# Will this change to a Trainium2 kernel pass its check?

The kernel runs 3 model parts in a row (stable3, qwenmoe, mobilellm) on the 8 cores of one Trainium2 chip. It is written with Tile and Bass and kept as a source tree under src/, which a build step joins into one file. The check builds it, runs it in the instruction-level simulator with the race detector on, and compares the outputs with a reference. The source before the change passes.

## The change

~~~diff
--- a/src/common/consts.py
+++ b/src/common/consts.py
@@ -1,34 +1,34 @@
 import numpy as np
-WIDTHS = {"ident": 128, "eighth": 96, "same32": 128, "ones": 128, "fold12": 32, "fold6": 128, "spread4": 128,
-          "lift": 128, "own6": 6, "rows18": 108}
+MAIN = {"ident": 128, "same32": 128, "lift": 128, "fold12": 32, "own6": 6}
+SMALL = {"fold6": 128, "rows18": 108, "spread4": 128}
+MADE = {"ones": 128, "eighth": 96}
 AT, WIDTH = {}, 0
-for _name, _w in WIDTHS.items():
-    AT[_name] = WIDTH
+for _name, _w in (MAIN | SMALL | MADE).items():
+    AT[_name] = (WIDTH, _w)
     WIDTH += _w
+MAIN_W, SMALL_W = sum(MAIN.values()), sum(SMALL.values())
 PLACE = 138
-def table():
-    p = np.arange(128)[:, None]
-    q = np.arange(128)[None, :]
-    t = {"ident": p == q}
-    t["eighth"] = (p == q) * 0.125
-    t["same32"] = (p % 32 == q % 32) & (p % 32 < 12)
-    t["ones"] = p >= 0 * q
-    t["fold12"] = (p // 48 * 6 + p % 6 == q) & (p < 96)
-    t["fold6"] = (p % 6 == q % 32) & (p < 48)
-    t["spread4"] = p == q // 32
+def tables():
+    p, q = np.arange(128)[:, None], np.arange(128)[None, :]
     up = (p // 64 == q // 64) & (p % 64 == q % 64 - 32)
     down = (p // 64 == q // 64) & (p % 64 == q % 64 + 32)
-    t["lift"] = up * 1.0 - down * 1.0
-    t["own6"] = p // 18 == q
-    t["rows18"] = (p % 6 == q // 18) & (p < 48)
-    cols = [np.broadcast_to(t[n], (128, 128))[:, :w] for n, w in WIDTHS.items()]
-    c = np.arange(PLACE)[None, :]
-    r = p % 32
-    for n in range(4):
-        cols.append((p // 32 == n) & (r < 12) & (c == 42 + r // 6 * 48 + r % 6))
-    return np.ascontiguousarray(np.concatenate(cols, axis=1).astype(np.float32))
+    t = {
+        "ident": p == q,
+        "same32": (p % 32 == q % 32) & (p % 32 < 12),
+        "lift": up * 1.0 - down * 1.0,
+        "fold12": (p // 48 * 6 + p % 6 == q) & (p < 96),
+        "own6": p // 18 == q,
+        "fold6": p % 6 == q % 32,
+        "rows18": p % 6 == q // 18,
+        "spread4": p == q // 32,
+    }
+    main = np.concatenate([t[n][:, :w] for n, w in MAIN.items()], axis=1)
+    small = np.concatenate([t[n][:48, :w] for n, w in SMALL.items()], axis=1)
+    r, c = np.arange(12)[:, None], np.arange(PLACE)[None, :]
+    place = c == 42 + r // 6 * 48 + r % 6
+    return [np.ascontiguousarray(a.astype(np.float32)) for a in (main, small, place)]
 def embed(kit):
-    kit.table = kit.nc.inline_tensor(table(), name="table")
-    kit.c32 = {n: kit.mem["tab32"][:, a:a + WIDTHS[n]] for n, a in AT.items()}
-    kit.c16 = {n: kit.mem["tab16"][:, a:a + WIDTHS[n]] for n, a in AT.items()}
+    kit.tables = [kit.nc.inline_tensor(t, name=f"table{i}") for i, t in enumerate(tables())]
+    kit.c32 = {n: kit.mem["tab32"][:, a:a + w] for n, (a, w) in AT.items()}
+    kit.c16 = {n: kit.mem["tab16"][:, a:a + w] for n, (a, w) in AT.items()}
 
--- a/src/common/vectors.py
+++ b/src/common/vectors.py
@@ -1,4 +1,4 @@
-from src.common.consts import WIDTH
+from src.common.consts import MAIN_W, SMALL_W
 from src.common.kit import ALU, ds
 from src.common.lines import section
 SPREAD, TURN, GATES = 0, 1, 2
@@ -6,6 +6,7 @@
     nc, ins, mem, small = kit.nc, kit.ins, kit.mem, kit.lines["small"]
     rows = mem["rows"]
     for dst, src in (
+        (mem["tab32"][:48, MAIN_W:MAIN_W + SMALL_W], kit.tables[1][:, :]),
         (rows[0:4, 0:512], ins["qwenmoe_g_m"].rearrange("(n f) -> n f", n=4)),
         (rows[0:1, 512:656], ins["mobilellm_g_a"].rearrange("(o f) -> o f", o=1)),
         (rows[0:1, 656:800], ins["mobilellm_g_m"].rearrange("(o f) -> o f", o=1)),
@@ -14,9 +15,15 @@
         (mem["gates_in"][:], ins["qwenmoe_gates"][:, :]),
     ):
         small.inc(nc.scalar.dma_start(out=dst, in_=src), 16)
+def made(kit):
+    nc, mem, pool = kit.nc, kit.mem, kit.lines["pool"]
+    for ap in (kit.c32["ones"], kit.c16["ones"]):
+        pool.inc(nc.gpsimd.memset(ap, 1.0))
+    pool.wait(nc.gpsimd, pool.inc(nc.gpsimd.memset(mem["place32"][:], 0.0)))
     core = nc.gpsimd.partition_id()
-    placed = kit.table[:, WIDTH:].rearrange("p (n c) -> p n c", n=4)[:, :, ds(42 - core * 6, 96)]
-    kit.lines["place"].inc(nc.gpsimd.dma_start(out=mem["place32"][:], in_=placed), 16)
+    for n in range(4):
+        op = nc.gpsimd.dma_start(out=mem["place32"][32 * n:32 * n + 12, n, :], in_=kit.tables[2][:, ds(42 - core * 6, 96)])
+        kit.lines["place"].inc(op, 16)
 def spread(kit):
     nc, mem, lines = kit.nc, kit.mem, kit.lines
     pe, act, dve, pool = (lines[n] for n in ("pe", "act", "dve", "pool"))
@@ -50,7 +57,7 @@
         dve.inc(nc.vector.tensor_tensor(out=mem["turn"][:], in0=parts[:, 0], in1=parts[:, 1], op=ALU.add))
         pe.wait(nc.scalar, third)
         act.inc(nc.scalar.copy(out=mem["gates"][:].rearrange("p e t -> p (e t)"), in_=bank[GATES][:, 0:288]))
-        lines["place"].wait(nc.scalar, 16)
+        lines["place"].wait(nc.scalar, lines["place"].total)
         act.inc(nc.scalar.copy(out=mem["place"][:], in_=mem["place32"][:]))
         for line in (act, dve):
             for name in ("rows", "gates_in", "gain2", "turn", "turn_parts", "ga", "gm", "gates", "place", "place32", "tab16", "tab32"):
--- a/src/stable3/layer.py
+++ b/src/stable3/layer.py
@@ -1,20 +1,21 @@
 from src.common import vectors
-from src.common.consts import WIDTH
+from src.common.consts import MAIN_W
 from src.common.lines import section
 from src.stable3 import down, gate_up, norm
 def run(kit, upto):
     nc, mem, lines = kit.nc, kit.mem, kit.lines
     with section(kit, "stable3") as sec:
         kit.x_ready = lines["xin"].inc(nc.sync.dma_start(out=mem["x_all"][:], in_=kit.ins["stable3_x"][:, :]), 16)
-        lines["tab"].inc(nc.sync.dma_start(out=mem["tab32"][:], in_=kit.table[:, 0:WIDTH]), 16)
+        lines["tab"].inc(nc.sync.dma_start(out=mem["tab32"][:, 0:MAIN_W], in_=kit.tables[0][:, :]), 16)
         for i, name in enumerate(("stable3_g_m", "stable3_b_m")):
             src = kit.ins[name].rearrange("(c f) -> c f", c=5)
             lines["vin"].inc(nc.scalar.dma_start(out=mem["vec_in"][5 * i:5 * i + 5, :], in_=src), 16)
         pool = lines["pool"]
         pool.wait(nc.gpsimd, pool.inc(nc.gpsimd.memset(mem["minus_half"][:], -0.5)))
         kit.stream.issue("st_down3")
+        vectors.load(kit)
         std = norm.stats(kit)
-        vectors.load(kit)
+        vectors.made(kit)
         for name in ("out0", "out1", "out1b", "out2"):
             sec.ends(pool, pool.inc(nc.gpsimd.memset(mem[name][:], 0.0)), mem[name])
         vec = norm.gains(kit)
@@ -32,5 +33,7 @@
                 sec.ends(line, line.total, mem.bank[b])
         for name in ("rows", "gates_in"):
             sec.ends(lines["small"], lines["small"].total, mem[name])
-        sec.ends(lines["place"], 16, mem["place32"])
+        for name in ("tab16", "tab32", "place32"):
+            sec.ends(pool, pool.total, mem[name])
+        sec.ends(lines["place"], lines["place"].total, mem["place32"])
 
--- a/src/stable3/norm.py
+++ b/src/stable3/norm.py
@@ -1,3 +1,4 @@
+from src.common.consts import MAIN_W, SMALL_W
 from src.common.flip import flip
 from src.common.kit import ACT, ALU
 from src.common.rms import inv_root
@@ -7,13 +8,19 @@
     pe, act, dve = kit.lines["pe"], kit.lines["act"], kit.lines["dve"]
     kit.lines["tab"].wait(nc.scalar, 16)
     kit.lines["vin"].wait(nc.tensor, 32)
-    act.wait(nc.tensor, act.inc(nc.scalar.copy(out=mem["tab16"][:], in_=mem["tab32"][:])))
+    act.inc(nc.scalar.copy(out=mem["tab16"][:, 0:MAIN_W], in_=mem["tab32"][:, 0:MAIN_W]))
+    made = act.inc(nc.scalar.mul(kit.c16["eighth"], kit.c32["ident"][:, 0:96], 0.125))
+    act.wait(nc.tensor, made)
     op, ps = flip(kit, VEC, [mem["vec_in"][:, j:512:J] for j in range(J)], 10)
     pe.wait(nc.scalar, pe.inc(op))
     for v in range(2):
         src = ps[:, 0:40].rearrange("p (j v c) -> p v c j", j=J, v=2)[:, v]
         op = nc.scalar.copy(out=mem["vec1f"][:, v, :].rearrange("p (c j) -> p c j", j=J), in_=src)
-    return act.inc(op)
+    ready = act.inc(op)
+    kit.lines["small"].wait(nc.scalar, kit.lines["small"].total)
+    small = slice(MAIN_W, MAIN_W + SMALL_W)
+    act.inc(nc.scalar.copy(out=mem["tab16"][:48, small], in_=mem["tab32"][:48, small]))
+    return ready
 def stats(kit):
     nc, dve = kit.nc, kit.lines["dve"]
     x, st = kit.mem["x_all"], kit.mem["stat"]
~~~

## Review

The change splits one constant table into three tables, loaded by six DMAs, and on-chip fills. Which lines of src/ name the constants c32, c16, tab16, tab32, place32 and kit.table?

~~~text
$ grep -rnE 'c32|c16|tab16|tab32|place32|kit\.table|WIDTH|"place"' src
src/qwenmoe/down.py:16:        along(kit, [mem.bank[banks[i]][:96, at:at + width]], mem["place"][:, n, :], [mem["y0"][:, src:src + width]], i not in seen, False)
src/qwenmoe/layer.py:22:        ends(sec, shown, *(mem[t] for t in ("ht2", "silu2", "tmp2", "hid2", "gates", "part2", "place", "y0", "gain2", "tab16")), *mem.bank)
src/qwenmoe/layer.py:29:        tensors = [mem["hid2"], *(mem.bank[b] for b in DOWN_B)] + [mem["place"], mem["y0"]] * (0 in some)
src/qwenmoe/head.py:16:            mm = fold(kit, mem.bank[b], kit.c16["fold12"][:96, :], parts, 256)
src/qwenmoe/head.py:22:        summed = pe.inc(nc.tensor.matmul(mem.bank[SUM][:, 0:1], lhsT=kit.c32["same32"], rhs=st[:, 40:41], start=True, stop=True))
src/qwenmoe/head.py:35:        ends(sec, shown, *(mem[t] for t in ("got1", "sq2", "stat", "y0", "h2", "h2t", "tab16", "tab32", "gain2", "minus_half")),
src/stable3/down.py:7:        along(kit, [mem.bank[b][:96, :]], kit.c16["eighth"][:96, 0:96], [mem["x_all"][:, 512 * n:512 * n + 512]], True, False)
src/stable3/norm.py:10:    act.wait(nc.tensor, act.inc(nc.scalar.copy(out=mem["tab16"][:], in_=mem["tab32"][:])))
src/stable3/layer.py:2:from src.common.consts import WIDTH
src/stable3/layer.py:9:        lines["tab"].inc(nc.sync.dma_start(out=mem["tab32"][:], in_=kit.table[:, 0:WIDTH]), 16)
src/stable3/layer.py:29:            for name in ("x_all", "stat", "z1", "ht1", "silu1", "hid1", "part1", "tab16", "tab32", "vec_in", "vec1f", "minus_half"):
src/stable3/layer.py:35:        sec.ends(lines["place"], 16, mem["place32"])
src/stable3/rest.py:17:        along(kit, [ps], kit.c16["eighth"][:96, 0:96], [mem["x_all"][:, MAIN:]], True, False)
src/stable3/rest.py:23:        ends(sec, shown, mem["x_all"], mem["hid1"], mem["tab16"], mem["gain2"], mem["part_o"], mem.bank[0], mem.bank[BANK])
src/mobilellm/queries.py:9:    gq, qk, sel = mem["gq"], mem["qk"], kit.c16["fold6"][:48, 0:32]
src/mobilellm/queries.py:15:    nc.tensor.matmul(mem.bank[SS][:32, 0:1], lhsT=kit.c32["fold6"][:48, 0:32], rhs=squares, start=True, stop=True)
src/mobilellm/queries.py:16:    summed = pe.inc(nc.tensor.matmul(mem.bank[SS][:108, 1:2], lhsT=kit.c32["rows18"][:48, :], rhs=squares, start=True, stop=True))
src/mobilellm/mlp.py:13:    total = pe.inc(nc.tensor.matmul(mem.bank[SUM][:48, 0:1], lhsT=mem["ss_all"][:], rhs=kit.c32["ones"][:8, 0:1], start=True, stop=True))
src/mobilellm/mlp.py:17:    return dve.inc(nc.vector.tensor_scalar(out=mem["rdiag"][:], in0=kit.c32["ident"][:48, 0:48], scalar1=st[:48, 51:52], scalar2=None, op0=ALU.mult))
src/mobilellm/mlp.py:29:            spread = kit.lines["pe"].inc(nc.tensor.matmul(mem.bank[SCALE][:, 0:48], lhsT=kit.c32["ones"][:48, :], rhs=mem["rdiag"][:],
src/mobilellm/mlp.py:59:        names = ("h4a", "h4b", "ss_all", "stat", "minus_half", "rdiag", "r4", "gate4", "up4", "silu4", "hid4", "part4", "gain2", "tab16", "tab32")
src/mobilellm/project.py:13:                                  rhs=kit.c16["ident"][:48, 0:48], start=r == 0, stop=r == 7)
src/mobilellm/project.py:34:                mms = along(kit, [mem.bank[SQ][:48, 0:1]], mem["sq3"][:rows, i, :], [kit.c32["ones"][:rows, 0:1]], i == 0, i == 1)
src/mobilellm/project.py:56:        ends(sec, shown, *(mem[t] for t in ("gotf", "xt", "xg", "sq3", "pq", "ga", "gain2", "tab16", "tab32")),
src/mobilellm/finish.py:8:            nc.tensor.matmul(mem.bank[SUM][:48, first:first + rows], lhsT=mem["x2"][:rows, i, :], rhs=kit.c32["ident"][:rows, 0:rows],
src/mobilellm/finish.py:11:            mm = nc.tensor.matmul(mem.bank[SUM][:48, 0:144], lhsT=kit.c16["ident"][:48, 0:48], rhs=mem["got4"][:, r, :], start=False, stop=r == 7,
src/mobilellm/finish.py:15:        for name in ("got4", "x2", "y2", "tab16", "tab32"):
src/mobilellm/attend.py:40:        names = ("gq", "stat", "qk", "v_new", "qt", "turn", "sparse", "kt", "p", "pb", "pt", "dg", "pn", "mt", "gain2", "tab16", "tab32", "minus_half")
src/mobilellm/softmax.py:31:    diag = dve.inc(nc.vector.tensor_scalar(out=mem["dg"][:], in0=kit.c16["ident"][:108, 0:108], scalar1=p[:, NEW:NEW + 1], scalar2=st[:108, 52:53],
src/mobilellm/softmax.py:40:    spread = pe.inc(nc.tensor.matmul(mem.bank[PN][:SEQ, 0:108], lhsT=kit.c16["own6"][:108, :], rhs=mem["dg"][:], start=True, stop=True))
src/mobilellm/out.py:31:            mm = nc.tensor.matmul(mem.bank[SUM][0:1, 0:48], lhsT=kit.c32["ones"][:rows, 0:1], rhs=sq[:rows, i, :], start=i == 0, stop=i == 1)
src/mobilellm/out.py:34:        for name in ("mt_all", "xt", "x2", "pay", "sq4", "gm", "ss_row", "tab32"):
src/mobilellm/keys.py:20:                                                 kit.c16["ident"][:96, 0:96], tile_position=(0, 64 * g))
src/mobilellm/keys.py:30:        ends(sec, shown, mem["kt"], mem["tab16"], *(mem.bank[b] for b in KEY_FLIP))
src/schedule.py:25:    kit.lines = {name: Line(tc, name) for name in ("xin", "tab", "vin", "small", "place", "pe", "act", "dve", "pool")}
src/common/flip.py:8:        op = kit.nc.tensor.transpose(ps[:cols, at:at + width], view, kit.c16["ident"][:rows, 0:width])
src/common/warm.py:3:        kit.nc.tensor.matmul(kit.mem.bank[bank][:], lhsT=kit.c16["ident"], rhs=kit.mem["gain2"][:], start=True, stop=True)
src/common/outputs.py:8:        mm = fold(kit, ps, kit.c16["fold12"][:96, :], [mem[got][:, first + width * n:first + width * n + width] for n in range(blocks)], width)
src/common/outputs.py:10:        ends(sec, shown, mem[name], mem[got], mem["tab16"], ps)
src/common/arena.py:2:from src.common.consts import WIDTH
(63 lines in all)
~~~

The list stopped at 40 of 63 lines, but it shows readers of ident and fold6 in both table copies, of rows18 and ones in c32 and of eighth in c16, and that src/common/arena.py imports WIDTH. Where are tab16, tab32, place32 and place placed, and which tensors share their bytes?

~~~text
$ cat -n src/common/arena.py | sed -n '1,80p'
1	from contextlib import ExitStack
2	from src.common.consts import WIDTH
3	from src.common.kit import BF16, F32
4	FIXED = {
5	    "tab32": ([128, WIDTH], F32), "tab16": ([128, WIDTH], BF16), "place": ([128, 4, 96], BF16), "minus_half": ([128, 12], F32),
6	    "stat": ([128, 64], F32), "x_all": ([96, 2560], BF16), "vec_in": ([10, 512], BF16), "rows": ([4, 864], BF16), "gates_in": ([96, 3], BF16), "vec1f": ([128, 2, 20], F32),
7	    "hid1": ([128, 7, 96], BF16), "y0": ([128, 512], BF16), "gain2": ([128, 512], BF16), "gates": ([128, 3, 96], F32),
8	    "hid2": ([128, 12, 96], BF16), "part2": ([96, 2048], BF16), "part_o": ([96, 512], BF16),
9	    "got2": ([96, 2048], BF16), "got_o": ([96, 512], BF16), "y1a": ([96, 384], BF16), "y1b": ([64, 448], BF16), "y0r": ([32, 512], BF16),
10	    "xt": ([128, 2, 48], BF16), "xg": ([128, 2, 48], BF16), "sq3": ([128, 2, 48], F32), "ga": ([128, 2], F32), "turn": ([128, 128], BF16),
11	    "gm": ([128, 2], F32), "qk": ([128, 384], BF16), "v_new": ([32, 384], BF16), "qt": ([128, 3, 4, 6], BF16),
12	    "p": ([108, 193], F32), "pb": ([108, 193], BF16), "pt": ([96, 2, 108], BF16), "dg": ([108, 108], BF16), "pn": ([6, 108], BF16),
13	    "mt": ([128, 9, 6], BF16), "mt_all": ([128, 8, 54], BF16), "x2": ([128, 2, 48], F32), "sq4": ([128, 2, 48], F32), "pay": ([128, 2, 48], BF16),
14	    "ss_row": ([1, 48], F32), "ss_all": ([8, 48], F32), "h4a": ([128, 8, 48], BF16), "h4b": ([128, 48], BF16), "rdiag": ([48, 48], F32),
15	    "r4": ([128, 48], F32), "gate4": ([128, 144], F32), "up4": ([128, 144], F32), "silu4": ([128, 144], F32), "hid4": ([128, 3, 48], BF16),
16	    "part4": ([48, 1152], BF16), "got4": ([48, 8, 144], BF16), "y2": ([48, 144], BF16), "out2": ([48, 1152], BF16),
17	    "got1": ([96, 2048], BF16), "ht2": ([128, 8, 192], BF16), "gotf": ([48, 8, 144], BF16), "gq": ([48, 1922], BF16),
18	    "out0": ([96, 2560], BF16), "out1": ([96, 1152], BF16), "out1b": ([96, 896], BF16),
19	}
20	ZONES = {
21	    "low": {
22	        "z1": (0, [96, 2560], BF16), "ht1": (5120, [128, 20, 96], BF16), "silu1": (8960, [128, 672], F32), "part1": (11648, [96, 2048], BF16),
23	        "kt": (0, [128, 18, 194], BF16), "sparse": (7008, [128, 18 * 134], BF16), "pq": (11840, [48, 1922], BF16), 
24	    },
25	    "high": {
26	        "h2": (0, [128, 512], BF16), "h2t": (1024, [128, 16, 12], BF16), "turn_parts": (1408, [128, 2, 128], F32), "sq2": (2432, [128, 512], F32),
27	        "place32": (4480, [128, 4, 96], F32),
28	        "silu2": (0, [128, 2, 288], F32), "tmp2": (2304, [128, 288], F32),
29	    },
30	}
31	RING = 112 * 1024
32	def size_of(shape, dtype):
33	    n = 4 if dtype == F32 else 2
34	    for d in shape[1:]:
35	        n *= d
36	    return -(-n // 32) * 32
37	class Arena:
38	    def __init__(self, nc):
39	        self.nc, self.stack, self.t = nc, ExitStack(), {}
40	        self.start = -(-nc.sbuf_base // 32) * 32
41	        at = 0
42	        for name, (shape, dtype) in FIXED.items():
43	            self.put(name, shape, dtype, at)
44	            at += size_of(shape, dtype)
45	        for uses in ZONES.values():
46	            for name, (offset, shape, dtype) in uses.items():
47	                self.put(name, shape, dtype, at + offset)
48	            at += max(offset + size_of(shape, dtype) for offset, shape, dtype in uses.values())
49	        self.ring_at = at
50	        self.total = at + RING
51	        self.fence = self.stack.enter_context(nc.sbuf_tensor("arena", [128, self.total // 2], BF16))
52	        self.bank = [self.stack.enter_context(nc.psum_tensor(f"bank{i}", [128, 512], F32)) for i in range(8)]
53	    def put(self, name, shape, dtype, at):
54	        self.t[name] = self.nc.alloc_sbuf_tensor_at(name, shape, dtype, offset=self.start + at)
55	        return self.t[name]
56	    def __getitem__(self, name):
57	        return self.t[name]
~~~

The first grep printed no line of src/common/vectors.py. What does the whole file hold, with its waits and readers of the tables?

~~~text
$ cat -n src/common/vectors.py | sed -n '1,70p'
1	from src.common.consts import WIDTH
2	from src.common.kit import ALU, ds
3	from src.common.lines import section
4	SPREAD, TURN, GATES = 0, 1, 2
5	def load(kit):
6	    nc, ins, mem, small = kit.nc, kit.ins, kit.mem, kit.lines["small"]
7	    rows = mem["rows"]
8	    for dst, src in (
9	        (rows[0:4, 0:512], ins["qwenmoe_g_m"].rearrange("(n f) -> n f", n=4)),
10	        (rows[0:1, 512:656], ins["mobilellm_g_a"].rearrange("(o f) -> o f", o=1)),
11	        (rows[0:1, 656:800], ins["mobilellm_g_m"].rearrange("(o f) -> o f", o=1)),
12	        (rows[0:1, 800:832], ins["mobilellm_cos"][:, :]),
13	        (rows[0:1, 832:864], ins["mobilellm_sin"][:, :]),
14	        (mem["gates_in"][:], ins["qwenmoe_gates"][:, :]),
15	    ):
16	        small.inc(nc.scalar.dma_start(out=dst, in_=src), 16)
17	    core = nc.gpsimd.partition_id()
18	    placed = kit.table[:, WIDTH:].rearrange("p (n c) -> p n c", n=4)[:, :, ds(42 - core * 6, 96)]
19	    kit.lines["place"].inc(nc.gpsimd.dma_start(out=mem["place32"][:], in_=placed), 16)
20	def spread(kit):
21	    nc, mem, lines = kit.nc, kit.mem, kit.lines
22	    pe, act, dve, pool = (lines[n] for n in ("pe", "act", "dve", "pool"))
23	    rows, c16, c32, bank = mem["rows"], kit.c16, kit.c32, mem.bank
24	    with section(kit, "vectors") as sec:
25	        lines["small"].wait(nc.tensor, lines["small"].total)
26	        first = pe.inc(nc.tensor.matmul(bank[SPREAD][:], lhsT=c16["spread4"][:4, :], rhs=rows[0:4, 0:512], start=True, stop=True))
27	        one = c16["ident"][0:1, 0:1]
28	        for v in range(2):
29	            for i, (at, n) in enumerate(((0, 128), (128, 16))):
30	                at += 512 + 144 * v
31	                nc.tensor.matmul(bank[TURN][:n, 64 + 2 * v + i:65 + 2 * v + i], lhsT=rows[0:1, at:at + n], rhs=one, start=True, stop=True)
32	        second = pe.inc(nc.tensor.matmul(bank[TURN][:, 0:64], lhsT=c16["ones"][0:1, :], rhs=rows[0:1, 800:864], start=True, stop=True))
33	        for e in range(3):
34	            mm = nc.tensor.matmul(bank[GATES][:, 96 * e:96 * e + 96], lhsT=mem["gates_in"][:, e:e + 1].broadcast_to([96, 128]),
35	                                  rhs=c16["ident"][:96, 0:96], start=True, stop=True)
36	        third = pe.inc(mm)
37	        pe.wait(nc.scalar, first)
38	        act.inc(nc.scalar.copy(out=mem["gain2"][:], in_=bank[SPREAD][:]))
39	        pe.wait(nc.vector, second)
40	        parts = mem["turn_parts"]
41	        for k, name in enumerate(("ident", "lift")):
42	            angle = bank[TURN][:, 32 * k:32 * k + 32].rearrange("p (o f) -> p o f", o=1).broadcast_to([128, 4, 32])
43	            made = nc.vector.tensor_tensor(out=parts[:, k].rearrange("p (n f) -> p n f", n=4), in0=c32[name].rearrange("p (n f) -> p n f", n=4),
44	                                           in1=angle, op=ALU.mult)
45	        made = dve.inc(made)
46	        for v, name in enumerate(("ga", "gm")):
47	            for i, n in enumerate((128, 16)):
48	                nc.vector.tensor_copy(out=mem[name][:n, i:i + 1], in_=bank[TURN][:n, 64 + 2 * v + i:65 + 2 * v + i])
49	        dve.wait(nc.vector, made)
50	        dve.inc(nc.vector.tensor_tensor(out=mem["turn"][:], in0=parts[:, 0], in1=parts[:, 1], op=ALU.add))
51	        pe.wait(nc.scalar, third)
52	        act.inc(nc.scalar.copy(out=mem["gates"][:].rearrange("p e t -> p (e t)"), in_=bank[GATES][:, 0:288]))
53	        lines["place"].wait(nc.scalar, 16)
54	        act.inc(nc.scalar.copy(out=mem["place"][:], in_=mem["place32"][:]))
55	        for line in (act, dve):
56	            for name in ("rows", "gates_in", "gain2", "turn", "turn_parts", "ga", "gm", "gates", "place", "place32", "tab16", "tab32"):
57	                sec.ends(line, line.total, mem[name])
58	            for b in (SPREAD, TURN, GATES):
59	                sec.ends(line, line.total, bank[b])
~~~

place32 starts at 4480 in zone high and sq2 ends at 2432 + 128*0 + 512*4 = 4480, so they touch without overlap; silu2 and tmp2 lie lower. In spread the tensor engine waits for line small before reading spread4 and ones. Hazards: unordered reads of tab16 small columns and of ones; waits met by other increments; place32 order; stuck queues. Where is spread called in the layer?

~~~text
$ cat -n src/stable3/layer.py | sed -n '1,40p'
1	from src.common import vectors
2	from src.common.consts import WIDTH
3	from src.common.lines import section
4	from src.stable3 import down, gate_up, norm
5	def run(kit, upto):
6	    nc, mem, lines = kit.nc, kit.mem, kit.lines
7	    with section(kit, "stable3") as sec:
8	        kit.x_ready = lines["xin"].inc(nc.sync.dma_start(out=mem["x_all"][:], in_=kit.ins["stable3_x"][:, :]), 16)
9	        lines["tab"].inc(nc.sync.dma_start(out=mem["tab32"][:], in_=kit.table[:, 0:WIDTH]), 16)
10	        for i, name in enumerate(("stable3_g_m", "stable3_b_m")):
11	            src = kit.ins[name].rearrange("(c f) -> c f", c=5)
12	            lines["vin"].inc(nc.scalar.dma_start(out=mem["vec_in"][5 * i:5 * i + 5, :], in_=src), 16)
13	        pool = lines["pool"]
14	        pool.wait(nc.gpsimd, pool.inc(nc.gpsimd.memset(mem["minus_half"][:], -0.5)))
15	        kit.stream.issue("st_down3")
16	        std = norm.stats(kit)
17	        vectors.load(kit)
18	        for name in ("out0", "out1", "out1b", "out2"):
19	            sec.ends(pool, pool.inc(nc.gpsimd.memset(mem[name][:], 0.0)), mem[name])
20	        vec = norm.gains(kit)
21	        ready = norm.features(kit, std, vec)
22	        up_done = gate_up.matmuls(kit, ready)
23	        down.seed(kit)
24	        hid = gate_up.hidden(kit, up_done)
25	        done = down.matmuls(kit, hid)
26	        down.store(kit, done)
27	        kit.stream.issue(upto)
28	        for line in (lines["act"], lines["dve"]):
29	            for name in ("x_all", "stat", "z1", "ht1", "silu1", "hid1", "part1", "tab16", "tab32", "vec_in", "vec1f", "minus_half"):
30	                sec.ends(line, line.total, mem[name])
31	            for b in range(8):
32	                sec.ends(line, line.total, mem.bank[b])
33	        for name in ("rows", "gates_in"):
34	            sec.ends(lines["small"], lines["small"].total, mem[name])
35	        sec.ends(lines["place"], 16, mem["place32"])
~~~

The vectors file shows no act or pool wait on the tensor engine before lines 26 and 32. What order do norm.gains and the rest of src/stable3/norm.py set between the scalar and tensor engines?

~~~text
$ cat -n src/stable3/norm.py | sed -n '1,80p'
1	from src.common.flip import flip
2	from src.common.kit import ACT, ALU
3	from src.common.rms import inv_root
4	from src.stable3.config import CHUNKS, FLIP, J, VEC
5	def gains(kit):
6	    nc, mem = kit.nc, kit.mem
7	    pe, act, dve = kit.lines["pe"], kit.lines["act"], kit.lines["dve"]
8	    kit.lines["tab"].wait(nc.scalar, 16)
9	    kit.lines["vin"].wait(nc.tensor, 32)
10	    act.wait(nc.tensor, act.inc(nc.scalar.copy(out=mem["tab16"][:], in_=mem["tab32"][:])))
11	    op, ps = flip(kit, VEC, [mem["vec_in"][:, j:512:J] for j in range(J)], 10)
12	    pe.wait(nc.scalar, pe.inc(op))
13	    for v in range(2):
14	        src = ps[:, 0:40].rearrange("p (j v c) -> p v c j", j=J, v=2)[:, v]
15	        op = nc.scalar.copy(out=mem["vec1f"][:, v, :].rearrange("p (c j) -> p c j", j=J), in_=src)
16	    return act.inc(op)
17	def stats(kit):
18	    nc, dve = kit.nc, kit.lines["dve"]
19	    x, st = kit.mem["x_all"], kit.mem["stat"]
20	    kit.lines["xin"].wait(nc.vector, kit.x_ready)
21	    for c in range(CHUNKS):
22	        last = nc.vector.bn_stats(out=st[:96, 2 + 6 * c:8 + 6 * c], in_=x[:, 512 * c:512 * c + 512])
23	    dve.wait(nc.vector, dve.inc(last))
24	    done = dve.inc(nc.vector.bn_aggr(out=st[:96, 32:34], in_=st[:96, 2:32]))
25	    dve.wait(nc.vector, done)
26	    nc.vector.tensor_scalar(out=st[:96, 0:1], in0=st[:96, 32:33], scalar1=0.0, scalar2=None, op0=ALU.add)
27	    return inv_root(kit, st[:96, 1:2], st[:96, 33:34], st[:96, 34:35], 1)
28	def features(kit, std, vec_ready):
29	    nc, mem = kit.nc, kit.mem
30	    pe, dve, act = kit.lines["pe"], kit.lines["dve"], kit.lines["act"]
31	    x, z, st, ht, vec = mem["x_all"], mem["z1"], mem["stat"], mem["ht1"], mem["vec1f"]
32	    ready = []
33	    kit.lines["pool"].wait(nc.vector, std)
34	    zs = [dve.inc(nc.vector.tensor_scalar(out=z[:, 512 * c:512 * c + 512], in0=x[:, 512 * c:512 * c + 512], scalar1=st[:96, 0:1],
35	                                          scalar2=st[:96, 1:2], op0=ALU.subtract, op1=ALU.mult)) for c in range(CHUNKS)]
36	    for c in range(CHUNKS):
37	        dve.wait(nc.tensor, zs[c])
38	        if c == 4:
39	            ready[0][0].wait(nc.tensor, ready[0][1])
40	        op, ps = flip(kit, FLIP[c % 4], [z[:, 512 * c + j:512 * c + 512:J] for j in range(J)], 96)
41	        flipped = pe.inc(op)
42	        eng, line = ((nc.vector, dve), (nc.scalar, act))[c % 2]
43	        pe.wait(eng, flipped)
44	        if c < 2:
45	            act.wait(eng, vec_ready)
46	        for j in range(J):
47	            k = J * c + j
48	            src = ps[:, 96 * j:96 * j + 96]
49	            if line is dve:
50	                op = nc.vector.tensor_scalar(out=ht[:, k, :], in0=src, scalar1=vec[:, 0, k:k + 1], scalar2=vec[:, 1, k:k + 1],
51	                                             op0=ALU.mult, op1=ALU.add)
52	            else:
53	                op = nc.scalar.activation(out=ht[:, k, :], in_=src, func=ACT.Identity, scale=vec[:, 0, k:k + 1], bias=vec[:, 1, k:k + 1])
54	        ready.append((line, line.inc(op)))
55	    return ready
~~~

The order in spread hangs on what the lines mean. How do the line counters, wait, inc, total and the section ends work in src/common/lines.py?

~~~text
$ cat -n src/common/lines.py | sed -n '1,80p'
1	from contextlib import contextmanager
2	class Line:
3	    def __init__(self, tc, name):
4	        self.sem = tc.alloc_semaphore(name)
5	        self.name = name
6	        self.total = 0
7	        self.entry = 0
8	    def inc(self, inst, n=1):
9	        inst.then_inc(self.sem, n)
10	        self.total += n
11	        return self.total
12	    def wait(self, engine, count):
13	        engine.wait_ge(self.sem, max(0, count - self.entry))
14	class Section:
15	    def __init__(self):
16	        self.done = {}
17	    def ends(self, line, count, *tensors):
18	        self.done.setdefault((line.sem, count - line.entry), []).extend(t[:] for t in tensors)
19	@contextmanager
20	def section(kit, name):
21	    for line in kit.lines.values():
22	        line.entry = line.total
23	    kit.stream.begin()
24	    sec = Section()
25	    with kit.tc.tile_critical(name=name, done=sec.done):
26	        yield sec
27	        kit.stream.ends(sec)
28	        for line in kit.lines.values():
29	            if line.total > line.entry:
30	                sec.done.setdefault((line.sem, line.total - line.entry), [])
~~~

The grep showed the lines being made in src/schedule.py line 25. What order do the whole kernel's stages run in?

~~~text
$ cat -n src/schedule.py | sed -n '1,80p'
1	from concourse.engine_type import EngineType
2	from src.common import consts, outputs, vectors
3	from src.common.arena import Arena
4	from src.common.exchange import Exchange, mine_pieces, row_pieces
5	from src.common.kit import Kit
6	from src.common.lines import Line
7	from src.common.stream import Stream
8	from src.mobilellm import attend, finish, keys, mlp, out, project
9	from src.mobilellm import config as mobilellm_config
10	from src.mobilellm.config import MINE
11	from src.qwenmoe import config as qwenmoe_config
12	from src.qwenmoe import head
13	from src.qwenmoe import layer as qwenmoe
14	from src.stable3 import config as stable3_config
15	from src.stable3 import layer as stable3
16	from src.stable3 import rest as stable3_rest
17	def loads(ins):
18	    b = qwenmoe_config.loads_down(ins, "b", qwenmoe_config.B)
19	    return (stable3_config.loads(ins) + qwenmoe_config.loads_in(ins) + qwenmoe_config.loads_down(ins, "a", qwenmoe_config.A)
20	            + stable3_rest.loads(ins) + mobilellm_config.loads_project(ins) + mobilellm_config.loads_past(ins, "k") + b[:1]
21	            + mobilellm_config.loads_past(ins, "v") + b[1:3] + mobilellm_config.loads_out(ins) + b[3:] + mobilellm_config.loads_mlp(ins))
22	def run(tc, ins, outs):
23	    kit = Kit(tc, ins, outs)
24	    mem = kit.mem = Arena(kit.nc)
25	    kit.lines = {name: Line(tc, name) for name in ("xin", "tab", "vin", "small", "place", "pe", "act", "dve", "pool")}
26	    with mem.stack, tc.manual_schedule(engines={EngineType.Pool, EngineType.SP}), Exchange(kit) as x:
27	        kit.stream = Stream(kit, loads(ins))
28	        consts.embed(kit)
29	        first_layer(kit, mem, x)
30	        second_layer(kit, mem, x)
31	        third_layer(kit, mem, x)
32	def first_layer(kit, mem, x):
33	    stable3.run(kit, "qw_up31")
34	    x.at("y0 parts").rows_to_owners((mem["got1"], mem["part1"], 0, 2048))
35	def second_layer(kit, mem, x):
36	    vectors.spread(kit)
37	    head.run(kit)
38	    x.at("h2").slots_to_all(mem["ht2"], mem["h2t"])
39	    qwenmoe.run(kit, "qw_down_b0")
40	    x.at("y1 parts").features_to_owners(mem["gotf"], mem["part2"], MINE, hold=True)
41	    stable3_rest.run(kit)
42	    x.at("row parts").rows_to_owners((mem["got2"], mem["part2"], 0, 1152), (mem["got_o"], mem["part_o"], 0, 512))
43	def third_layer(kit, mem, x):
44	    nc, outs = kit.nc, kit.outs
45	    project.run(kit, "mo_up")
46	    x.at("qkv parts").sequences_to_owners(mem["gq"], mem["pq"])
47	    keys.run(kit)
48	    qwenmoe.rest(kit, (0,))
49	    attend.run(kit)
50	    x.at("mix").slots_to_all(mem["mt_all"], mem["mt"])
51	    qwenmoe.rest(kit, (1, 2))
52	    outputs.rows(kit, "y1a", "got2", 0, 3, 384, 1)
53	    outputs.rows(kit, "y0r", "got_o", 0, 1, 512, 7)
54	    out.run(kit, "mo_down")
55	    x.at("h4").mine_to_all(mem["h4a"], mem["h4b"], mem["pay"], mem["ss_row"], mem["ss_all"])
56	    qwenmoe.rest(kit, (3,))
57	    mlp.run(kit)
58	    x.at("rest parts").rows_to_owners((mem["got2"], mem["part2"], 1152, 2048))
59	    x.at("rows").to_rank0(row_pieces(mem["out0"], mem["y0"], 4, 512) + row_pieces(mem["out0"], mem["y0r"], 1, 512, 2048)
60	                          + row_pieces(mem["out1"], mem["y1a"], 3, 384))
61	    x.at("mlp parts").features_to_owners(mem["got4"], mem["part4"], MINE)
62	    nc.sync.dma_start(out=outs[0][:, :], in_=mem["out0"][:])
63	    nc.sync.dma_start(out=outs[1][:, 0:1152], in_=mem["out1"][:])
64	    outputs.rows(kit, "y1b", "got2", 1152, 2, 448, 6)
65	    x.at("rest rows").to_rank0(row_pieces(mem["out1b"], mem["y1b"], 2, 448))
66	    finish.run(kit)
67	    x.at("y2 rows").to_rank0(mine_pieces(mem["out2"], mem["y2"], MINE))
68	    nc.sync.dma_start(out=outs[1][:, 1152:], in_=mem["out1b"][:])
69	    nc.sync.dma_start(out=outs[2][:, :], in_=mem["out2"][:])
~~~

spread runs in its own section after stable3; the ends of tab16, tab32 and place32 are among those that can hand over the ACT and Pool writes. src/common/lines.py shows tile_critical with a done argument. Which pages of docs/ speak of tile_critical or its done counts?

~~~text
$ grep -rnE 'tile_critical|done=' docs
(library or docs, not printed)
~~~

The docs grep points to 02-tile.md lines 118 to 160 on sections with done. What orders the entry of a section to listed and unlisted tensors, and when are counts valid?

~~~text
$ cat -n docs/trainium-docs/programming-models/02-tile.md | sed -n '84,163p'
(library or docs, not printed)
~~~

The pages showed that listed tiles are waited for under all their keys, with counts taken from section entry. norm.py imports inv_root from src/common/rms.py. What does inv_root write, and what does the gpsimd queue wait for there?

~~~text
$ cat -n src/common/rms.py | sed -n '1,20p'
1	from src.common.kit import ALU
2	def inv_root(kit, out, total, scratch, width, eps=1e-6):
3	    nc, dve, pool = kit.nc, kit.lines["dve"], kit.lines["pool"]
4	    rows = out.shape[0]
5	    var = dve.inc(nc.vector.tensor_scalar(out=scratch, in0=total, scalar1=1.0 / width, scalar2=eps, op0=ALU.mult, op1=ALU.add))
6	    dve.wait(nc.gpsimd, var)
7	    return pool.inc(nc.gpsimd.tensor_tensor(out=out, in0=scratch, in1=kit.mem["minus_half"][:rows, 0:1], op=ALU.pow))
~~~

rms.py line 7 puts the pow on gpsimd ahead of the new fills and adds one pool count. The first grep listed queries.py lines 9, 15 and 16 as readers of fold6 and rows18. How many rows do these matmuls read, including sel?

~~~text
$ cat -n src/mobilellm/queries.py | sed -n '1,60p'
1	from src.common.evacuate import deal
2	from src.common.flip import flip
3	from src.common.kit import ACT, ALU, F32
4	from src.common.products import fold
5	from src.common.rms import inv_root
6	from src.mobilellm.config import FLIP, NEW, QK, ROT, SEQ, SS, V
7	def add(kit):
8	    nc, mem, pe = kit.nc, kit.mem, kit.lines["pe"]
9	    gq, qk, sel = mem["gq"], mem["qk"], kit.c16["fold6"][:48, 0:32]
10	    jobs = []
11	    for half, b in enumerate(QK):
12	        mm = fold(kit, mem.bank[b], sel, [gq[:, 384 * c + 192 * half:384 * c + 192 * half + 192] for c in range(4)], 192)
13	        jobs.append((pe, pe.inc(mm), qk[:, 192 * half:192 * half + 192], mem.bank[b][:, 0:192]))
14	    squares = gq[:, 1920:1922].bitcast(F32)
15	    nc.tensor.matmul(mem.bank[SS][:32, 0:1], lhsT=kit.c32["fold6"][:48, 0:32], rhs=squares, start=True, stop=True)
16	    summed = pe.inc(nc.tensor.matmul(mem.bank[SS][:108, 1:2], lhsT=kit.c32["rows18"][:48, :], rhs=squares, start=True, stop=True))
17	    v_folded = pe.inc(nc.tensor.matmul(mem.bank[V][0:32, 0:384], lhsT=sel, rhs=gq[:, 1536:1920], start=True, stop=True))
18	    return deal(kit, jobs), summed, v_folded
19	def scales(kit, summed):
20	    nc, mem, st = kit.nc, kit.mem, kit.mem["stat"]
21	    kit.lines["pe"].wait(nc.vector, summed)
22	    inv_root(kit, st[:108, 47:48], mem.bank[SS][:108, 1:2], st[:108, 45:46], 1152)
23	    return inv_root(kit, st[:32, 46:47], mem.bank[SS][:32, 0:1], st[:32, 44:45], 1152)
24	def rotate(kit, halves):
25	    nc, mem, pe, dve = kit.nc, kit.mem, kit.lines["pe"], kit.lines["dve"]
26	    qk = mem["qk"]
27	    for line, count in halves:
28	        line.wait(nc.tensor, count)
29	    op, ps = flip(kit, FLIP, [qk[:, 128 * j:128 * j + 128] for j in range(3)], 128)
30	    [(_, flipped)] = deal(kit, [(pe, pe.inc(op), mem["qt"][:], ps[:, 0:384].rearrange("p (j c b) -> p j c b", j=3, c=4)[:, :, :, 0:SEQ])])
31	    dve.wait(nc.tensor, flipped)
32	    turned = pe.inc(nc.tensor.matmul(mem.bank[ROT][:, 0:72], lhsT=mem["turn"][:], rhs=mem["qt"][:].rearrange("p j c b -> p (j c b)"),
33	                                     start=True, stop=True))
34	    rot = mem.bank[ROT][:, 0:72].rearrange("p (j c b) -> p j c b", j=3, c=4)
35	    shown = []
36	    for g, name in enumerate(("dve", "act")):
37	        rows = slice(64 * g, 64 * g + 64)
38	        sparse = mem["sparse"][rows].rearrange("p (b m w) -> p b m w", b=SEQ, m=3)[:, :, :, 3 * g:3 * g + 3]
39	        new = mem["kt"][rows].rearrange("p (b m) s -> p b m s", b=SEQ)[:, :, :, NEW]
40	        shown += deal(kit, [(pe, turned, sparse, rot[rows, :, 0:3, :].rearrange("p h m b -> p b m h")),
41	                            (pe, turned, new, rot[rows, :, 3, :].rearrange("p m b -> p b m"))], name)
42	    return shown
43	def late(kit, rooted, v_folded):
44	    nc, mem, st, pool = kit.nc, kit.mem, kit.mem["stat"], kit.lines["pool"]
45	    pool.wait(nc.vector, rooted)
46	    scale = kit.lines["dve"].inc(nc.vector.tensor_scalar(out=st[:108, 48:49], in0=st[:108, 47:48], scalar1=0.125, scalar2=None, op0=ALU.mult))
47	    pool.wait(nc.scalar, rooted)
48	    kit.lines["pe"].wait(nc.scalar, v_folded)
49	    kit.lines["act"].inc(nc.scalar.activation(out=mem["v_new"][:], in_=mem.bank[V][0:32, 0:384], func=ACT.Copy, scale=st[0:32, 46:47]))
50	    return scale
~~~

The readers in queries.py stay within 48 rows of fold6 and rows18. No hazard that was opened is seen to fire; the order of completions inside one engine was not settled by a line. Does the changed kernel pass the check?

## Verdict

1. The change loads 422 columns by line tab, 364 columns of 48 rows by line small, and fills ones on Pool; eighth is made by ACT in tab16. The width stays 422 + 364 + 224 = 1010.
2. Unordered reads of tab16 weigh most. The old PE wait followed the whole ACT copy; the new one does not cover the small columns or ones. PE reads them first in spread (vectors.py lines 26 and 32), a later section. layer.py lists tab16 and tab32 under the final act, dve and now pool counts, and 02-tile.md line 147 requires all keys. Closed.
3. Unwritten rows: fold6 and rows18 are read on 48 rows, spread4 on 4, and no listed reader takes c32 eighth. Closed.
4. Counts: small ends at 7 x 16 = 112 and place at 4 x 16 = 64, both full totals. std is pool count 2, from minus_half and pow; the fills are issued later on Pool. In-order completion is likely, not read.
5. place32: Pool waits for its memset before the four DMAs, whose rows and slots match the old mask. It starts at byte 4480, where sq2 ends. Both keys are listed. Closed.
6. Queues: the seven small DMAs precede the ACT wait, and pow precedes the fills. No cycle is seen.

Forecast: passes.

## The check

~~~text
tile_stack_stable3_qwenmoe_mobilellm.py: 37 modules, 1313 lines
Relative error of output 0 in the simulator: 3.066e-03
Relative error of output 1 in the simulator: 4.716e-03
Relative error of output 2 in the simulator: 6.289e-03
1 passed
~~~

## What the pass rests on

The check passed, with relative errors of 3.066e-03, 4.716e-03 and 6.289e-03, so no hazard fired in this run. The pool key on tab16 in src/stable3/layer.py is the line that hands the Pool fill of ones to the later section. Does the check fail when tab16 alone is taken from that list?

Pool fills the columns ones of tab16 in vectors.made, and the tensor engine first reads them in spread without a pool wait of its own. The key (pool, pool.total) on tab16 makes Tile wait there for the fill. Without it tab16 counts as finished at the act and dve totals, and no act or dve wait read in stable3 follows the fills, since the only pool wait read there on an engine other than Pool is for std, issued before them. The race detector should name the memset and the matmul.

~~~diff
--- a/src/stable3/layer.py
+++ b/src/stable3/layer.py
@@ -33,7 +33,7 @@
                 sec.ends(line, line.total, mem.bank[b])
         for name in ("rows", "gates_in"):
             sec.ends(lines["small"], lines["small"].total, mem[name])
-        for name in ("tab16", "tab32", "place32"):
+        for name in ("tab32", "place32"):
             sec.ends(pool, pool.total, mem[name])
         sec.ends(lines["place"], lines["place"].total, mem["place32"])
 
~~~

The build should succeed and the simulator should stop with a RaceCondition on tab16, between the Pool memset of c16 ones and the matmul in spread, vectors.py, that reads row 0 of ones.

~~~text
tile_stack_stable3_qwenmoe_mobilellm.py: 37 modules, 1313 lines
Relative error of output 0 in the simulator: 3.066e-03
Relative error of output 1 in the simulator: 4.716e-03
Relative error of output 2 in the simulator: 6.289e-03
1 passed
~~~

The check passed without the pool key on tab16, so that key alone is not what the check rests on; which other order covers ones was not shown. The next choice is the new wait for line small in gains, between the table load and the ACT copy of columns 422 to 785. Does the check fail without it?

The rows 0 to 47 of fold6, rows18 and spread4 reach tab32 by the first DMA of vectors.load, on line small, and ACT copies them to tab16 at the end of gains. The wait for lines small total is what makes ACT wait for that DMA; its tab wait covers the first 422 columns and its pe wait covers the flip of vec_in. Without it nothing read orders the DMA before the copy, so the race detector should name them.

~~~diff
--- a/src/stable3/norm.py
+++ b/src/stable3/norm.py
@@ -17,7 +17,6 @@
         src = ps[:, 0:40].rearrange("p (j v c) -> p v c j", j=J, v=2)[:, v]
         op = nc.scalar.copy(out=mem["vec1f"][:, v, :].rearrange("p (c j) -> p c j", j=J), in_=src)
     ready = act.inc(op)
-    kit.lines["small"].wait(nc.scalar, kit.lines["small"].total)
     small = slice(MAIN_W, MAIN_W + SMALL_W)
     act.inc(nc.scalar.copy(out=mem["tab16"][:48, small], in_=mem["tab32"][:48, small]))
     return ready
~~~

The build should succeed and the simulator should stop in stable3 with a RaceCondition between the DMA into tab32[:48] and the ACT copy of these columns.

~~~text
tile_stack_stable3_qwenmoe_mobilellm.py: 37 modules, 1312 lines
E   concourse.bass_interp.WorkerRaceCondition: Worker process crashed during simulation: 1 (exit code 1), 2 (exit code 1), 3 (exit code 1), 4 (exit code 1), 5 (exit code 1), 6 (exit code 1), 7 (exit code 1), 8 (exit code 1)
E   Worker 1 raised bass_rust.RaceCondition: Single-core race (core 0)
E   READ(timed_kernel/tab32_94) without proper synchronization with prior op WRITE(timed_kernel/tab32_94) that updates small to 16, but this READ only waited on small >= 0. The prior op is SDMA packets on HWDGE queue of Activation (qActDynamicHW) engines 0,1,2,3,4,5,6,7,8,9,10,11,12,13,14,15 (#2 on engine 0).
E   Prior Instruction I-243 : ACT DMACopy out=[dt.float32@timed_kernel/tab32_94_set+422:[[1010, 48], [1, 364]]] in=[dt.float32@table1_set:[[364, 48], [1, 364]]] queue=qActDynamicHW mode=Copy oob_is_err=True cce_op=AluOpType.bypass single_packet=False ant_dge_precooked=True  update:S[small]+=16 layer=timed_kernel
E   Current Instruction I-289 : ACT TensorCopy out=[dt.bfloat16@timed_kernel/tab16_95_set+422:[[1010, 48], [1, 364]]] in=[dt.float32@timed_kernel/tab32_94_set+422:[[1010, 48], [1, 364]]]  update:S[act]++1 layer=timed_kernel
E   Prior WRITE AP: PhysicalAccessPattern(ap=[[1010, 48], [1, 364]], offset=422, dtype=dt.float32, dynamic_ap_info=None, memref='timed_kernel/tab32_94', memsetref='timed_kernel/tab32_94_set', shape_register=None, bass_ap=None)
E   Current READ AP: PhysicalAccessPattern(ap=[[1010, 48], [1, 364]], offset=422, dtype=dt.float32, dynamic_ap_info=None, memref='timed_kernel/tab32_94', memsetref='timed_kernel/tab32_94_set', shape_register=None, bass_ap=None)
E   Shadow view of prior WRITE:8
E   Shadow view of current READ:8
E   Prior Instruction Traceback:
E     File "test_sim_stack_stable3_qwenmoe_mobilellm.py", line 1161, in test_tile_stack_stable3_qwenmoe_mobilellm
E       _rtest()
E     File "test_sim_stack_stable3_qwenmoe_mobilellm.py", line 867, in test_tile_stack_stable3_qwenmoe_mobilellm
E       _ret = tile_stack_stable3_qwenmoe_mobilellm_kernel(tc, ins, outs)
E     File "src/main.py:6, in tile_stack_stable3_qwenmoe_mobilellm_kernel
E       schedule__run(tc, ins, outs)
E     File "src/schedule.py:29, in schedule__run
E       schedule__first_layer(kit, mem, x)
E     File "src/schedule.py:33, in schedule__first_layer
E       stable3_layer__run(kit, "qw_up31")
E     File "src/stable3/layer.py:16, in stable3_layer__run
E       common_vectors__load(kit)
E     File "src/common/vectors.py:17, in common_vectors__load
E       small.inc(nc.scalar.dma_start(out=dst, in_=src), 16)
E   Current Instruction Traceback:
E     File "test_sim_stack_stable3_qwenmoe_mobilellm.py", line 1161, in test_tile_stack_stable3_qwenmoe_mobilellm
E       _rtest()
E     File "test_sim_stack_stable3_qwenmoe_mobilellm.py", line 867, in test_tile_stack_stable3_qwenmoe_mobilellm
E       _ret = tile_stack_stable3_qwenmoe_mobilellm_kernel(tc, ins, outs)
E     File "src/main.py:6, in tile_stack_stable3_qwenmoe_mobilellm_kernel
E       schedule__run(tc, ins, outs)
E     File "src/schedule.py:29, in schedule__run
E       schedule__first_layer(kit, mem, x)
E     File "src/schedule.py:33, in schedule__first_layer
E       stable3_layer__run(kit, "qw_up31")
E     File "src/stable3/layer.py:21, in stable3_layer__run
E       vec = stable3_norm__gains(kit)
E     File "src/stable3/norm.py:21, in stable3_norm__gains
E       act.inc(nc.scalar.copy(out=mem["tab16"][:48, small], in_=mem["tab32"][:48, small]))
E   caused by RuntimeError: in instruction I-289: OpDebugInfo(OpDebugInfoData { op_name: None, tensorizer_id: None, filename: Some("tile_stack_stable3_qwenmoe_mobilellm.py"), lineno: Some(1132), bass_funcname: Some("stable3_norm__gains"), kernel_name: Some("test_tile_stack_stable3_qwenmoe_mobilellm:timed_kernel"), 
E   (The other workers' errors are in this exception's `raised`, and on stderr.)
1 failed
~~~

## Why

In src/stable3/norm.py, gains makes ACT wait for semaphore small at its total before it copies columns 422 to 785 of tab32, rows 0 to 47, into tab16. The check passed with that wait; without it the run failed with a RaceCondition on tab32 between the DMA of table1, which updates small to 16, and this copy. The runs do not isolate what orders the Pool fill of ones before its reads.

The verdict held, but the first try slipped in taking the pool key on tab16 in src/stable3/layer.py as needed: without it the check passed, with the same count still listed for tab32 and place32.

In these runs, ACT's copy of table columns held behind a wait for the semaphore of the DMA that loaded them, and failed where that wait was removed.

Read before the verdict: src/common/arena.py:1-80, src/common/vectors.py:1-70, src/stable3/layer.py:1-40, src/stable3/norm.py:1-80, src/common/lines.py:1-80, src/schedule.py:1-80, docs/trainium-docs/programming-models/02-tile.md:84-163, src/common/rms.py:1-20, src/mobilellm/queries.py:1-60.
